# Will this change to a Trainium2 kernel pass its check?

The kernel runs 3 model parts in a row (electra, cnx2, lstm) on the 8 cores of one Trainium2 chip. It is written with Tile and Bass and kept as a source tree under src/, which a build step joins into one file. The check builds it, runs it in the instruction-level simulator with the race detector on, and compares the outputs with a reference. The source before the change passes.

## The change

~~~diff
--- a/src/common/map.py
+++ b/src/common/map.py
@@ -5,7 +5,7 @@
 def place(a):
     small = a.stack(0, constants.PLAN + cnx2.CONSTS + cnx2.SHARED + lstm.CONSTS)
     weights = a.stack(small, electra.WEIGHTS)
-    assert a.stack(small, lstm.MLP) <= weights
+    assert a.stack(small, lstm.MLP + lstm.POST_ROWS) <= weights
     kept = a.stack(weights, electra.KEPT + cnx2.MAIL + cnx2.KEPT)
     state = a.stack(kept, lstm.STATE)
     bridge = a.stack(state, electra.CONSTS + electra.BRIDGE)
--- a/src/common/stream.py
+++ b/src/common/stream.py
@@ -8,7 +8,7 @@
         self.env, self.at, self.used, self.own = env, 0, {}, 0
         self.ring = [env.tc.alloc_semaphore(f"load{i}") for i in range(RING)]
     def enter(self):
-        self.used = {}
+        self.used, self.here = {}, {}
     def issue(self, s, loads, queue=None, gate=None):
         eng, marks = queue or self.env.nc.sync, []
         if gate:
@@ -29,5 +29,9 @@
             self.start(s, self.env.nc.gpsimd, load, self.env.tc.alloc_semaphore(f"pload{self.own}"), LOADED)
     def start(self, s, eng, load, sem, count):
         eng.dma_start(out=load.dst, in_=load.src).then_inc(sem, LOADED)
+        self.here.setdefault(load.name, []).append((sem, count))
         s.done_at.setdefault((sem, count), []).append(self.env.arena[load.name][:])
+    def hold(self, engine, name):
+        for sem, count in self.here.get(name, []):
+            engine.wait_ge(sem, count)
 
--- a/src/electra/back.py
+++ b/src/electra/back.py
@@ -101,9 +101,9 @@
     a, nc = env.arena, env.nc
     with section(env, "e_back") as s:
         marks, residual = mix_out(env, s)
+        for b in range(2):
+            prepare.cols(env, s, b, (3, b))
         hid = up(env, s, marks)
-        for b in range(2):
-            prepare.cols(env, s, b, (2, b))
         prepare.diagonals(env, s, 0, 0, 7)
         prepare.fold_down(env, s, 0)
         marks, y0 = down(env, s, hid, residual)
--- a/src/electra/front.py
+++ b/src/electra/front.py
@@ -71,11 +71,11 @@
     mix = a["e_mixT"]
     with section(env, "e_attend") as s:
         pe, act, dve, pool = s.pe, s.act, s.dve, s.pool
-        mail = Mail(env, "e_mix")
+        mail = env.mix_mail = Mail(env, "e_mix")
         s.lines(mail.arrived, mail.sent)
         nc.gpsimd.memset(mix[:, 0:HALO], 0.0)
         zeros = pool(nc.gpsimd.memset(mix[:, A_AT - HALO - 2:A_AT], 0.0))
-        scored, expd, normed, turned, copied, mixed, kept = {}, {}, {}, {}, {}, {}, {}
+        scored, peaked, expd, normed, turned, copied, mixed, kept = ({} for _ in range(8))
         def scores(n):
             sc, t = a.banks[n % 2], ORDER[n]
             if n >= 2:
@@ -83,20 +83,20 @@
             for i in range(2):
                 mm = nc.tensor.matmul(sc[:, i, 0:320], lhsT=a["e_qT"][:, 128 * t:128 * t + 128], rhs=a["e_kT"][:, 320 * i:320 * i + 320], start=True, stop=True)
             scored[n] = pe(mm)
+        def peak(n):
+            pe.hold(nc.vector, scored[n])
+            peaked[n] = dve(nc.vector.tensor_reduce(out=a["e_max"][:, n:n + 1], in_=a.banks[n % 2][:, :, 0:320], axis=mybir.AxisListType.XY, op=Op.max, negate=True))
         def soften(n):
-            sc, p, t = a.banks[n % 2], a["e_p"][:, n % 2, :], ORDER[n]
-            pe.hold(nc.vector, scored[n])
-            m = dve(nc.vector.tensor_reduce(out=a["e_max"][:, t:t + 1], in_=sc[:, :, 0:320], axis=mybir.AxisListType.XY, op=Op.max, negate=True))
-            dve.hold(nc.scalar, m)
+            dve.hold(nc.scalar, peaked[n])
             if n >= 2:
                 pe.hold(nc.scalar, turned[n - 2])
-            expd[n] = act(nc.scalar.activation(p.rearrange("p (i c) -> p i c", i=2), sc[:, :, 0:320], Act.Exp, bias=a["e_max"][:, t:t + 1], accum_out=a["e_sum"][:, t:t + 1]))
+            expd[n] = act(nc.scalar.activation(a["e_p"][:, n % 2, :].rearrange("p (i c) -> p i c", i=2), a.banks[n % 2][:, :, 0:320], Act.Exp,
+                                               bias=a["e_max"][:, n:n + 1], accum_out=a["e_sum"][:, n:n + 1]))
         def normalize(n):
-            p, t = a["e_p"][:, n % 2, :], ORDER[n]
+            p, total = a["e_p"][:, n % 2, :], a["e_sum"][:, n:n + 1]
             act.hold(nc.vector, expd[n])
-            r = dve(nc.vector.reciprocal(a["e_sum"][:, t:t + 1], a["e_sum"][:, t:t + 1]))
-            dve.hold(nc.vector, r)
-            normed[n] = dve(nc.vector.tensor_scalar_mul(p, p, a["e_sum"][:, t:t + 1]))
+            dve.hold(nc.vector, dve(nc.vector.reciprocal(total, total)))
+            normed[n] = dve(nc.vector.tensor_scalar_mul(p, p, total))
         def turn(n):
             p, pt, ps = a["e_p"][:, n % 2, :], a["e_pT"][:, n % 2, :, :], a.banks[2][:, n % 2, :].bitcast(BF16)
             dve.hold(nc.tensor, normed[n])
@@ -122,15 +122,19 @@
             kept[n] = dve(nc.vector.tensor_scalar(out=mix[:, at:at + 128], in0=mx, scalar1=a["e_bv32"][:], scalar2=None, op0=Op.add))
         scores(0)
         scores(1)
+        peak(0)
         soften(0)
+        peak(1)
         for n in range(TILES + 1):
             if n + 1 < TILES:
                 soften(n + 1)
+            if n + 2 < TILES:
+                scores(n + 2)
             if n < TILES:
                 normalize(n)
                 turn(n)
             if n + 2 < TILES:
-                scores(n + 2)
+                peak(n + 2)
             if n:
                 combine(n - 1)
             if n == 3:
--- a/src/electra/loads.py
+++ b/src/electra/loads.py
@@ -23,8 +23,9 @@
            Load("e_res", res[WIN - HALO:WIN, :], x[bass.ds((pid * B_ROWS + 304) % 640, HALO), :]),
            Load("e_res", res[WIN:KEEP, :], x[bass.ds(pid * A_ROWS, A_ROWS), :])]
     up = ins["electra_w_up"].rearrange("(k p) c -> p k c", p=128)
-    down = ins["electra_w_down"].rearrange("(k p) c -> p k c", p=128)
     out += [Load("e_wup", a["e_wup"][:, :, 1024 * h:1024 * h + 1024], up[:, :, 1024 * h:1024 * h + 1024]) for h in range(2)]
-    out += [Load("e_wdown", a["e_wdown"][:, 8 * h:8 * h + 8, :], down[:, 8 * h:8 * h + 8, :]) for h in range(2)]
     return out
+def third(env):
+    a, down = env.arena, env.ins["electra_w_down"].rearrange("(k p) c -> p k c", p=128)
+    return [Load("e_wdown", a["e_wdown"][:, 8 * h:8 * h + 8, :], down[:, 8 * h:8 * h + 8, :]) for h in range(2)]
 
--- a/src/lstm/layer.py
+++ b/src/lstm/layer.py
@@ -1,14 +1,14 @@
 from src.common.lines import section
 from src.common.exchange import Mail
-from src.lstm import prepare, rows
+from src.lstm import loads, prepare, rows
 from src.lstm.config import GROUP, STEPS
 from src.lstm.post import Post
 from src.lstm.recur import Recurrence
 PLAN = {
-    4: ["0.project"], 5: ["0.share_x", "0.stats"], 6: ["0.turn"], 7: ["0.up"], 8: ["0.down", "1.project"],
-    9: ["0.share_parts", "1.share_x", "1.stats"], 10: ["0.total", "1.turn"], 11: ["0.share_out", "1.up"],
+    4: ["0.project"], 5: ["0.share_x", "0.stats"], 6: ["0.turn"], 8: ["1.project"], 9: ["1.share_x", "1.stats"], 10: ["1.turn"], 11: ["0.up"],
 }
-TAIL = ["1.down", "2.project", "1.share_parts", "2.share_x", "2.stats", "2.turn", "2.up", "1.total", "1.share_out", "2.down", "2.share_parts", "2.total", "2.share_out"]
+TAIL = ["2.project", "0.down", "2.share_x", "0.share_parts", "1.up", "2.stats", "2.turn", "1.down", "1.share_parts", "2.up", "0.total", "2.down", "2.share_parts",
+        "0.share_out", "1.total", "1.share_out", "2.total", "2.share_out"]
 SENDS = ("share_x", "share_parts", "share_out")
 def run(env):
     state = [Mail(env, f"l_h{i}") for i in range(2)]
@@ -23,6 +23,7 @@
             for p in posts:
                 p.enter(s)
             rec = Recurrence(env, s, state)
+            rec.loads = env.lstm_loads = env.lstm_loads if q else loads.mlp(env)
             for i in range(GROUP * q, GROUP * q + GROUP):
                 step(env, s, rec, posts, i)
             rec.close()
@@ -55,6 +56,9 @@
             rec.mails[(i - 1) % 2].arrived.hold(e, rec.arrived[i])
     if i:
         posts[(i - 1) // GROUP].keep(i - 1)
+        n = 4 if len(rec.loads) > 7 else 1
+        gate = (rec.mails[(i - 1) % 2].arrived, rec.arrived[i]) if i in rec.arrived else None
+        env.stream.issue(s, [rec.loads.pop(0) for _ in range(min(n, len(rec.loads)))], gate=gate)
     for name in names:
         if name.split(".")[1] in SENDS:
             stage(posts, name)
@@ -70,10 +74,10 @@
             stage(posts, name)
     if i in (0, 1, 2):
         rows.turn(env, s, i)
-    if i == 3:
+    if i == 8:
         prepare.mlp_bias(env, s)
-    if i in (4, 5, 6):
-        posts[0].mark("wmup", s.pool, prepare.mlp_gain(env, s, range(4 * (i - 4), 4 * (i - 3))))
+    if i in (8, 9, 10):
+        posts[0].mark("wmup", s.pool, prepare.mlp_gain(env, s, range(4 * (i - 8), 4 * (i - 7))))
     if i in (1, 2, 7):
         g = {1: 0, 2: 1, 7: 2}[i]
         s.act.hold(nc.gpsimd, s.act.n)
--- a/src/lstm/loads.py
+++ b/src/lstm/loads.py
@@ -10,18 +10,21 @@
     return out + [Load("l_bin", a["l_bin"][:], b_in.partition_broadcast(128))]
 def w_in(env):
     src = env.ins["lstm_w_in"].rearrange("(k p) (g u) -> p k g u", p=128, g=4)[:, :, :, bass.ds(env.pid["sp"] * UNITS, UNITS)]
-    return [Load("l_win", env.arena["l_win"][:, :, g, :], src[:, :, g, :]) for g in range(4)]
+    return [Load("l_win", env.arena["l_win"][:, 6 * h:6 * h + 6, g, :], src[:, 6 * h:6 * h + 6, g, :]) for g in range(4) for h in range(2)]
 def w_back(env):
     src = env.ins["lstm_w_back"].rearrange("(r s q) (g u) -> r g q s u", r=8, s=SLOTS, q=16, g=4)[:, :, :, :, bass.ds(env.pid["sp"] * UNITS, UNITS)]
     return [Load("l_wback", env.arena["l_wback"][16 * r:16 * r + 16, :, g, :], src[r, g]) for r in range(8) for g in range(4)]
-def mlp(env):
+def mlp_small(env):
     a, ins = env.arena, env.ins
     out = columns.loads(env, "l_stage", [ins[f"lstm_{n}"] for n in ("g_m", "b_m", "b_mup")])
     out += [Load("l_bo", a["l_bo"][:], ins["lstm_b_o"].partition_broadcast(128)), Load("l_bmd", a["l_bmd"][:], ins["lstm_b_mdown"].partition_broadcast(128))]
+    return out
+def mlp(env):
+    a, ins = env.arena, env.ins
     wo = ins["lstm_w_o"].rearrange("(r s q) c -> r q s c", r=8, s=SLOTS, q=16)
-    out += [Load("l_wo", a["l_wo"][16 * r:16 * r + 16, :, :], wo[r]) for r in range(8)]
+    out = [Load("l_wo", a["l_wo"][16 * r:16 * r + 16, :, :], wo[r]) for r in range(8)]
     up = ins["lstm_w_mup"].rearrange("(k p) c -> p k c", p=128)
-    out += [Load("l_wmup", a["l_wmup"][:, 6 * h:6 * h + 6, :], up[:, 6 * h:6 * h + 6, :]) for h in range(2)]
+    out += [Load("l_wmup", a["l_wmup"][:, 3 * h:3 * h + 3, :], up[:, 3 * h:3 * h + 3, :]) for h in range(4)]
     down = ins["lstm_w_mdown"].rearrange("(m p) c -> p m c", p=128)
-    return out + [Load("l_wmdown", a["l_wmdown"][:], down)]
+    return out + [Load("l_wmdown", a["l_wmdown"][:, m, :], down[:, m, :]) for m in range(3)]
 
--- a/src/lstm/plan.py
+++ b/src/lstm/plan.py
@@ -11,9 +11,12 @@
     ("l_if", (128, 2, 2 * V), F32), ("l_o", (128, 2, V), F32), ("l_gc", (128, 2 * V), F32), ("l_m", (128, 2 * V), F32), ("l_tc", (128, V), F32),
     ("l_h", (128, V), BF16), ("l_hs", (V, 2, 128), BF16),
 ]
+POST_ROWS = [
+    ("l_y1r", (128, 3, 768), BF16), ("l_tr", (128, SLOTS, ROWS), BF16), ("l_xall", (128, 2, 8, UNITS), BF16), ("l_nT", (128, 2, SLOTS, ROWS), BF16),
+]
 POST = [
-    ("l_y1r", (128, 3, 768), BF16), ("l_tr", (128, SLOTS, ROWS), BF16), ("l_xres", (128, 2, UNITS), F32), ("l_xo", (128, 2, UNITS), F32), ("l_xs", (128, UNITS), BF16),
-    ("l_xall", (128, 8, UNITS), BF16), ("l_stats", (128, 24), F32), ("l_mv", (128, 8), F32), ("l_nx", (128, H), BF16), ("l_nT", (128, SLOTS, ROWS), BF16),
+    ("l_xres", (128, 2, UNITS), F32), ("l_xo", (128, 3, UNITS), F32), ("l_xs", (128, UNITS), BF16),
+    ("l_stats", (128, 24), F32), ("l_mv", (128, 2, 8), F32), ("l_nx", (128, H), BF16),
     ("l_hid", (128, 3, ROWS), BF16), ("l_psend", (128, H), BF16), ("l_precv", (128, 2, 8, UNITS), BF16),
     ("l_own", (128, UNITS), BF16), ("l_out", (128, 3, 8, UNITS), BF16),
 ]
--- a/src/lstm/post.py
+++ b/src/lstm/post.py
@@ -35,7 +35,7 @@
         self.s.done(self.s.pool, self.s.pool.n, "l_y1r", "l_bo", "l_xres")
     def project(self):
         a, nc, s, g = self.a, self.nc, self.s, self.g
-        ps, xo = s.take((2, 0))[:, 0:UNITS], a["l_xo"][:, g % 2, :]
+        ps, xo = s.take((2, 0))[:, 0:UNITS], a["l_xo"][:, g, :]
         self.hold("kept", nc.tensor)
         for c in range(SLOTS):
             mm = nc.tensor.matmul(ps, lhsT=a["l_tr"][:, c, :], rhs=a["l_wo"][:, weight_slot(c), :], start=c == 0, stop=c == SLOTS - 1)
@@ -55,33 +55,33 @@
         s.done(s.pool, s.pool.n, "l_xo", "l_xs", "l_bmd")
     def share_x(self):
         self.hold("xs", self.nc.gpsimd)
-        m = self.x_mail.send(self.env, self.a["l_xall"][:], self.a["l_xs"][:], "repeat", "R p f -> S p R f")
+        m = self.x_mail.send(self.env, self.a["l_xall"][:, self.g % 2, :, :], self.a["l_xs"][:], "repeat", "R p f -> S p R f")
         self.mark("xall", self.x_mail.arrived, m)
         self.s.done(self.x_mail.arrived, m, "l_xall")
         self.mark("x_sent", self.x_mail.sent, self.x_mail.sent.n)
         self.s.done(self.x_mail.sent, self.x_mail.sent.n, "l_xs")
     def stats(self):
         a, nc, s = self.a, self.nc, self.s
-        x = a["l_xall"][:].rearrange("p r f -> p (r f)")
+        x, mv = a["l_xall"][:, self.g % 2, :, :].rearrange("p r f -> p (r f)"), a["l_mv"][:, self.g % 2, :]
         self.hold("xall", nc.vector)
         for i in range(3):
             norm.row_chunk_stats(self.env, s, a["l_stats"][:], i, x[:, 512 * i:512 * i + 512])
-        m = norm.row_scale(self.env, s, a["l_stats"][:], 3, a["l_mv"][:], EPS, root="pool")
+        m = norm.row_scale(self.env, s, a["l_stats"][:], 3, mv, EPS, root="pool")
         self.mark("scale", s.pool, m)
         s.done(s.dve, s.dve.n, "l_xall", "l_stats", "l_mv")
         s.done(s.pool, m, "l_mv", "half")
     def turn(self):
         a, nc, s = self.a, self.nc, self.s
-        x = a["l_xall"][:].rearrange("p r f -> p (r f)")
+        x, mv = a["l_xall"][:, self.g % 2, :, :].rearrange("p r f -> p (r f)"), a["l_mv"][:, self.g % 2, :]
         self.hold("scale", nc.vector)
         for h in range(2):
-            m = norm.row_normal(self.env, s, a["l_nx"][:, 768 * h:768 * h + 768], x[:, 768 * h:768 * h + 768], a["l_mv"][:])
+            m = norm.row_normal(self.env, s, a["l_nx"][:, 768 * h:768 * h + 768], x[:, 768 * h:768 * h + 768], mv)
             s.dve.hold(nc.tensor, m)
             ps = s.take((2, h)).bitcast(BF16)
             for c in range(6):
                 mm = nc.tensor.transpose(ps[:, 128 * c:128 * c + 128], a["l_nx"][:, 768 * h + 128 * c:768 * h + 128 * c + 128], a["ident"][:])
             m = s.pe(mm)
-            out, src = a["l_nT"][:, 6 * h:6 * h + 6, :], ps[:, 0:768].rearrange("p (c r) -> p c r", c=6)
+            out, src = a["l_nT"][:, self.g % 2, 6 * h:6 * h + 6, :], ps[:, 0:768].rearrange("p (c r) -> p c r", c=6)
             if h == 0:
                 s.pe.hold(nc.scalar, m)
                 self.mark("nT0", s.act, s.act(nc.scalar.activation(out, src, Act.Copy)))
@@ -100,7 +100,7 @@
         for m in ms:
             ps = s.take((3, 0))[:, ROWS * m:ROWS * m + ROWS]
             for k in range(SLOTS):
-                mm = nc.tensor.matmul(ps, lhsT=a["l_wmup"][:, k, 128 * m:128 * m + 128], rhs=a["l_nT"][:, k, :], start=k == 0, stop=k == SLOTS - 1)
+                mm = nc.tensor.matmul(ps, lhsT=a["l_wmup"][:, k, 128 * m:128 * m + 128], rhs=a["l_nT"][:, self.g % 2, k, :], start=k == 0, stop=k == SLOTS - 1)
             s.pe.hold(nc.scalar, s.pe(mm))
             self.mark("hid", s.act, s.act(nc.scalar.activation(a["l_hid"][:, m, :], ps, Act.Relu, bias=a["l_bmup"][:, m:m + 1])))
             s.give((3, 0), s.act, s.act.n)
@@ -109,6 +109,7 @@
     def down(self, ns=range(3)):
         a, nc, s = self.a, self.nc, self.s
         self.hold("hid", nc.tensor)
+        self.env.stream.hold(nc.tensor, "l_wmdown")
         for e in (nc.scalar, nc.vector):
             self.hold_sent("p_sent", e)
         for n in ns:
@@ -147,7 +148,7 @@
         s.pe.hold(nc.vector, m)
         self.hold("xo", nc.vector)
         self.hold_sent("o_sent", nc.vector)
-        self.mark("own", s.dve, s.dve(nc.vector.tensor_tensor(out=a["l_own"][:], in0=ps, in1=a["l_xo"][:, g % 2, :], op=Op.add)))
+        self.mark("own", s.dve, s.dve(nc.vector.tensor_tensor(out=a["l_own"][:], in0=ps, in1=a["l_xo"][:, g, :], op=Op.add)))
         s.give((3, 0), s.dve, s.dve.n)
         s.done(s.pe, m, "l_precv", "ident", a.banks[3][:])
         s.done(s.dve, s.dve.n, "l_own", "l_xo", a.banks[3][:])
--- a/src/lstm/recur.py
+++ b/src/lstm/recur.py
@@ -60,9 +60,9 @@
         dst = a["l_hT"][:, i + 1, :].rearrange("p (k f) -> p k f", k=3)
         self.arrived[i + 1] = mail.send(env, dst, hs, "repeat", "R (k q) f -> S (R q) k f", k=3, q=16)
     def close(self):
-        s, banks = self.s, [b[:] for b in self.env.arena.banks]
+        s, banks = self.s, [b[:] for b in self.env.arena.banks[0:2]]
         s.done(s.pe, s.pe.n, "l_hT", "l_wback", "l_win", "y1t", "l_bin", "part", "l_h", "ident", *banks)
-        s.done(s.act, s.act.n, "l_if", "l_o", "l_gc", "l_tc", *banks)
+        s.done(s.act, s.act.n, "l_if", "l_o", "l_gc", "l_tc", banks[0])
         s.done(s.dve, s.dve.n, "l_if", "l_o", "l_gc", "l_m", "l_tc", "l_h", "l_hs", *banks)
         for mail in self.mails:
             if mail.arrived.n:
--- a/src/schedule.py
+++ b/src/schedule.py
@@ -18,19 +18,17 @@
     exchange.hello(env)
     env.read_core_index()
     with section(env, "stream_e") as s:
-        env.stream.issue_pool(s, eloads.rows(env) + columns.loads(env, "e_stage", eloads.vectors(env)))
+        env.stream.issue_pool(s, eloads.rows(env) + columns.loads(env, "e_stage", eloads.vectors(env)) + cloads.small(env, 0) + cloads.small(env, 1))
         env.stream.issue(s, eloads.second(env))
-    with section(env, "stream_c") as s:
-        for b in range(2):
-            env.stream.issue(s, cloads.small(env, b) + cloads.weights(env, b))
-        env.stream.issue(s, lloads.initial(env) + lloads.w_in(env) + lloads.w_back(env))
     front.transpose_x(env)
     front.project(env)
     front.attend(env)
     front.columns_of(env)
+    with section(env, "stream_c") as s:
+        env.stream.issue(s, eloads.third(env) + cloads.weights(env, 0) + cloads.weights(env, 1), gate=(env.mix_mail.arrived, 0))
     back.run(env)
-    with section(env, "stream1") as s:
-        env.stream.issue(s, lloads.mlp(env))
+    with section(env, "stream_l") as s:
+        env.stream.issue(s, lloads.initial(env) + lloads.mlp_small(env) + lloads.w_in(env) + lloads.w_back(env))
     cnx2.run_block(env, 0)
     back.store(env)
     cnx2.run_block(env, 1)
~~~

## Review

The diff splits POST into POST_ROWS and POST, doubles l_xall, l_nT and l_mv by group parity, and reorders PLAN and TAIL in src/lstm/layer.py so that groups overlap. Reading src/lstm/post.py around those hunks: which waits guard each post tile, and which of l_hid, l_psend, l_precv, l_own and l_out are indexed by group?

~~~text
$ cat -n src/lstm/post.py | sed -n '1,80p'
1	from concourse import bass, mybir
2	from concourse.alu_op_type import AluOpType as Op
3	from src.common import norm
4	from src.common.arena import BF16
5	from src.common.exchange import Mail
6	from src.lstm.config import BATCH, EPS, H, ROWS, SLOTS, UNITS, weight_slot
7	Act = mybir.ActivationFunctionType
8	class Post:
9	    def __init__(self, env, g, before):
10	        self.env, self.g, self.a, self.nc, self.before = env, g, env.arena, env.nc, before
11	        self.x_mail, self.p_mail, self.o_mail = (Mail(env, f"l_{n}{g}") for n in ("x", "p", "o"))
12	        self.marks, self.s = {}, None
13	    def enter(self, s):
14	        self.s, self.marks = s, {}
15	        for m in (self.x_mail, self.p_mail, self.o_mail):
16	            s.lines(m.arrived, m.sent)
17	    def mark(self, key, line, m):
18	        self.marks[key] = (line, m)
19	    def hold(self, key, engine):
20	        if key in self.marks:
21	            line, m = self.marks[key]
22	            line.hold(engine, m)
23	    def hold_sent(self, key, engine):
24	        if self.before:
25	            self.before.hold(key, engine)
26	    def keep(self, step):
27	        a, i = self.a, step % 4
28	        src = a["l_hT"][:, step + 1, :].rearrange("p (c b) -> p c b", b=BATCH)
29	        self.mark("kept", self.s.dve, self.s.dve(self.nc.vector.tensor_copy(out=a["l_tr"][:, :, BATCH * i:BATCH * i + BATCH], in_=src)))
30	        self.s.done(self.s.dve, self.s.dve.n, "l_tr", "l_hT")
31	    def residual(self):
32	        a, g = self.a, self.g
33	        src = a["l_y1r"][:, g, bass.ds(self.env.pid["pool"] % 4 * UNITS, UNITS)]
34	        self.mark("xres", self.s.pool, self.s.pool(self.nc.gpsimd.tensor_tensor(out=a["l_xres"][:, g % 2, :], in0=src, in1=a["l_bo"][:], op=Op.add)))
35	        self.s.done(self.s.pool, self.s.pool.n, "l_y1r", "l_bo", "l_xres")
36	    def project(self):
37	        a, nc, s, g = self.a, self.nc, self.s, self.g
38	        ps, xo = s.take((2, 0))[:, 0:UNITS], a["l_xo"][:, g % 2, :]
39	        self.hold("kept", nc.tensor)
40	        for c in range(SLOTS):
41	            mm = nc.tensor.matmul(ps, lhsT=a["l_tr"][:, c, :], rhs=a["l_wo"][:, weight_slot(c), :], start=c == 0, stop=c == SLOTS - 1)
42	        m = s.pe(mm)
43	        s.pe.hold(nc.vector, m)
44	        self.hold("xres", nc.vector)
45	        x = s.dve(nc.vector.tensor_tensor(out=xo, in0=ps, in1=a["l_xres"][:, g % 2, :], op=Op.add))
46	        s.give((2, 0), s.dve, x)
47	        s.dve.hold(nc.gpsimd, x)
48	        self.hold_sent("x_sent", nc.gpsimd)
49	        c = s.pool(nc.gpsimd.tensor_copy(out=a["l_xs"][:], in_=xo))
50	        self.mark("xs", s.pool, c)
51	        s.pool.hold(nc.gpsimd, c)
52	        self.mark("xo", s.pool, s.pool(nc.gpsimd.tensor_tensor(out=xo, in0=xo, in1=a["l_bmd"][:], op=Op.add)))
53	        s.done(s.pe, m, "l_tr", "l_wo", a.banks[2][:])
54	        s.done(s.dve, x, "l_xres", "l_xo", a.banks[2][:])
55	        s.done(s.pool, s.pool.n, "l_xo", "l_xs", "l_bmd")
56	    def share_x(self):
57	        self.hold("xs", self.nc.gpsimd)
58	        m = self.x_mail.send(self.env, self.a["l_xall"][:], self.a["l_xs"][:], "repeat", "R p f -> S p R f")
59	        self.mark("xall", self.x_mail.arrived, m)
60	        self.s.done(self.x_mail.arrived, m, "l_xall")
61	        self.mark("x_sent", self.x_mail.sent, self.x_mail.sent.n)
62	        self.s.done(self.x_mail.sent, self.x_mail.sent.n, "l_xs")
63	    def stats(self):
64	        a, nc, s = self.a, self.nc, self.s
65	        x = a["l_xall"][:].rearrange("p r f -> p (r f)")
66	        self.hold("xall", nc.vector)
67	        for i in range(3):
68	            norm.row_chunk_stats(self.env, s, a["l_stats"][:], i, x[:, 512 * i:512 * i + 512])
69	        m = norm.row_scale(self.env, s, a["l_stats"][:], 3, a["l_mv"][:], EPS, root="pool")
70	        self.mark("scale", s.pool, m)
71	        s.done(s.dve, s.dve.n, "l_xall", "l_stats", "l_mv")
72	        s.done(s.pool, m, "l_mv", "half")
73	    def turn(self):
74	        a, nc, s = self.a, self.nc, self.s
75	        x = a["l_xall"][:].rearrange("p r f -> p (r f)")
76	        self.hold("scale", nc.vector)
77	        for h in range(2):
78	            m = norm.row_normal(self.env, s, a["l_nx"][:, 768 * h:768 * h + 768], x[:, 768 * h:768 * h + 768], a["l_mv"][:])
79	            s.dve.hold(nc.tensor, m)
80	            ps = s.take((2, h)).bitcast(BF16)
~~~

Lines 1 to 80 show that enter empties the marks, that l_tr, l_xs and l_stats have one copy, that l_xo was indexed by g % 2, and that hold_sent asks the previous post. The copies of l_hid, l_psend, l_precv, l_own and l_out are not shown there. Reading on: how do up, down, share_parts, total and share_out index and guard those tiles?

~~~text
$ cat -n src/lstm/post.py | sed -n '80,159p'
80	            ps = s.take((2, h)).bitcast(BF16)
81	            for c in range(6):
82	                mm = nc.tensor.transpose(ps[:, 128 * c:128 * c + 128], a["l_nx"][:, 768 * h + 128 * c:768 * h + 128 * c + 128], a["ident"][:])
83	            m = s.pe(mm)
84	            out, src = a["l_nT"][:, 6 * h:6 * h + 6, :], ps[:, 0:768].rearrange("p (c r) -> p c r", c=6)
85	            if h == 0:
86	                s.pe.hold(nc.scalar, m)
87	                self.mark("nT0", s.act, s.act(nc.scalar.activation(out, src, Act.Copy)))
88	                s.give((2, 0), s.act, s.act.n)
89	            else:
90	                s.pe.hold(nc.vector, m)
91	                self.mark("nT1", s.dve, s.dve(nc.vector.tensor_copy(out=out, in_=src)))
92	                s.give((2, 1), s.dve, s.dve.n)
93	        s.done(s.pe, s.pe.n, "l_nx", "ident", a.banks[2][:])
94	        s.done(s.act, s.act.n, "l_nT", a.banks[2][:])
95	        s.done(s.dve, s.dve.n, "l_nT", "l_nx", "l_mv", "l_xall", a.banks[2][:])
96	    def up(self, ms=range(3)):
97	        a, nc, s = self.a, self.nc, self.s
98	        for key in ("nT0", "nT1", "wmup"):
99	            self.hold(key, nc.tensor)
100	        for m in ms:
101	            ps = s.take((3, 0))[:, ROWS * m:ROWS * m + ROWS]
102	            for k in range(SLOTS):
103	                mm = nc.tensor.matmul(ps, lhsT=a["l_wmup"][:, k, 128 * m:128 * m + 128], rhs=a["l_nT"][:, k, :], start=k == 0, stop=k == SLOTS - 1)
104	            s.pe.hold(nc.scalar, s.pe(mm))
105	            self.mark("hid", s.act, s.act(nc.scalar.activation(a["l_hid"][:, m, :], ps, Act.Relu, bias=a["l_bmup"][:, m:m + 1])))
106	            s.give((3, 0), s.act, s.act.n)
107	        s.done(s.pe, s.pe.n, "l_nT", "l_wmup", a.banks[3][:])
108	        s.done(s.act, s.act.n, "l_hid", "l_bmup", a.banks[3][:])
109	    def down(self, ns=range(3)):
110	        a, nc, s = self.a, self.nc, self.s
111	        self.hold("hid", nc.tensor)
112	        for e in (nc.scalar, nc.vector):
113	            self.hold_sent("p_sent", e)
114	        for n in ns:
115	            bank = ((3, 1), (2, 0), (2, 1))[n]
116	            ps = s.take(bank)
117	            for m in range(3):
118	                mm = nc.tensor.matmul(ps, lhsT=a["l_hid"][:, m, :], rhs=a["l_wmdown"][:, m, 512 * n:512 * n + 512], start=m == 0, stop=m == 2)
119	            m = s.pe(mm)
120	            out = a["l_psend"][:, 512 * n:512 * n + 512]
121	            if n == 1:
122	                s.pe.hold(nc.scalar, m)
123	                self.mark(f"part{n}", s.act, s.act(nc.scalar.activation(out, ps, Act.Copy)))
124	                s.give(bank, s.act, s.act.n)
125	            else:
126	                s.pe.hold(nc.vector, m)
127	                self.mark(f"part{n}", s.dve, s.dve(nc.vector.tensor_copy(out=out, in_=ps)))
128	                s.give(bank, s.dve, s.dve.n)
129	        s.done(s.pe, s.pe.n, "l_hid", "l_wmdown", a.banks[2][:], a.banks[3][:])
130	        s.done(s.act, s.act.n, "l_psend", a.banks[2][:])
131	        s.done(s.dve, s.dve.n, "l_psend", a.banks[2][:], a.banks[3][:])
132	    def share_parts(self):
133	        for n in range(3):
134	            self.hold(f"part{n}", self.nc.gpsimd)
135	        m = self.p_mail.send(self.env, self.a["l_precv"][:, self.g % 2, :, :], self.a["l_psend"][:], "rearrange", "R p (S f) -> S p R f")
136	        self.mark("precv", self.p_mail.arrived, m)
137	        self.s.done(self.p_mail.arrived, m, "l_precv")
138	        self.mark("p_sent", self.p_mail.sent, self.p_mail.sent.n)
139	        self.s.done(self.p_mail.sent, self.p_mail.sent.n, "l_psend")
140	    def total(self):
141	        a, nc, s, g = self.a, self.nc, self.s, self.g
142	        ps = s.take((3, 0))[:, 0:UNITS]
143	        self.hold("precv", nc.tensor)
144	        for r in range(8):
145	            mm = nc.tensor.matmul(ps, lhsT=a["ident"][:], rhs=a["l_precv"][:, g % 2, r, :], start=r == 0, stop=r == 7)
146	        m = s.pe(mm)
147	        s.pe.hold(nc.vector, m)
148	        self.hold("xo", nc.vector)
149	        self.hold_sent("o_sent", nc.vector)
150	        self.mark("own", s.dve, s.dve(nc.vector.tensor_tensor(out=a["l_own"][:], in0=ps, in1=a["l_xo"][:, g % 2, :], op=Op.add)))
151	        s.give((3, 0), s.dve, s.dve.n)
152	        s.done(s.pe, m, "l_precv", "ident", a.banks[3][:])
153	        s.done(s.dve, s.dve.n, "l_own", "l_xo", a.banks[3][:])
154	    def share_out(self):
155	        self.hold("own", self.nc.gpsimd)
156	        m = self.o_mail.send(self.env, self.a["l_out"][:, self.g, :, :], self.a["l_own"][:], "repeat", "R p f -> S p R f")
157	        self.s.done(self.o_mail.arrived, m, "l_out")
158	        self.mark("o_sent", self.o_mail.sent, self.o_mail.sent.n)
159	        self.s.done(self.o_mail.sent, self.o_mail.sent.n, "l_own")
~~~

Lines 135 and 145 show two l_precv copies by g % 2, while l_hid, l_psend and l_own have one. Open hazards: 2.share_parts landing on another core's slot 0 before its 0.total; tiles in the former electra weights; load counts behind the new stream hold; the shorter done lists in recur.py; the electra reordering. Opening Mail, imported from src.common.exchange: does send wait for the receiver's readers?

~~~text
$ cat -n src/common/exchange.py | sed -n '1,60p'
1	from src.common.lines import Line, section
2	ARRIVED = 16
3	class Mail:
4	    def __init__(self, env, name):
5	        self.arrived = Line(env.tc, f"{name}_in", ARRIVED, fresh=True)
6	        self.sent = Line(env.tc, f"{name}_out", env.nc.gpsimd.remote_dma_broadcast_local_sem_inc)
7	    def send(self, env, dst, src, kind, pattern, **sizes):
8	        env.nc.gpsimd.remote_dma_broadcast_einops(dst, src, self.arrived.sem, self.sent.sem, sizes=sizes or None, **{kind: pattern})
9	        self.arrived.n += ARRIVED
10	        self.sent.n += self.sent.step
11	        return self.arrived.n
12	def hello(env):
13	    a = env.arena
14	    with section(env, "hello") as s:
15	        mail = Mail(env, "hello")
16	        s.lines(mail.arrived, mail.sent)
17	        m = mail.send(env, a["hello"][:].rearrange("p (r f) -> p r f", f=1), a["half"][0:1, 0:1], "repeat", "R p f -> S p R f")
18	        s.done(mail.arrived, m, "hello")
19	        s.done(mail.sent, mail.sent.n, "half")
~~~

In exchange.py lines 7 to 11 send queues the broadcast, increments arrived and sent, and holds nothing for a receiver's readers, so another wait must order a receiver's 0.total before a peer's 2.share_parts. Opening src/lstm/layer.py: where do PLAN and TAIL run within a step, which section covers steps 8 to 11 and TAIL, and do hidden-state messages stand between them?

~~~text
$ cat -n src/lstm/layer.py | sed -n '1,80p'
1	from src.common.lines import section
2	from src.common.exchange import Mail
3	from src.lstm import prepare, rows
4	from src.lstm.config import GROUP, STEPS
5	from src.lstm.post import Post
6	from src.lstm.recur import Recurrence
7	PLAN = {
8	    4: ["0.project"], 5: ["0.share_x", "0.stats"], 6: ["0.turn"], 7: ["0.up"], 8: ["0.down", "1.project"],
9	    9: ["0.share_parts", "1.share_x", "1.stats"], 10: ["0.total", "1.turn"], 11: ["0.share_out", "1.up"],
10	}
11	TAIL = ["1.down", "2.project", "1.share_parts", "2.share_x", "2.stats", "2.turn", "2.up", "1.total", "1.share_out", "2.down", "2.share_parts", "2.total", "2.share_out"]
12	SENDS = ("share_x", "share_parts", "share_out")
13	def run(env):
14	    state = [Mail(env, f"l_h{i}") for i in range(2)]
15	    posts = [None]
16	    for g in range(3):
17	        posts.append(Post(env, g, posts[-1]))
18	    posts = posts[1:]
19	    for q in range(3):
20	        with section(env, f"lstm{q}") as s:
21	            for m in state:
22	                s.lines(m.arrived, m.sent)
23	            for p in posts:
24	                p.enter(s)
25	            rec = Recurrence(env, s, state)
26	            for i in range(GROUP * q, GROUP * q + GROUP):
27	                step(env, s, rec, posts, i)
28	            rec.close()
29	        if q == 0:
30	            rows.store(env)
31	    with section(env, "lstm_tail") as s:
32	        for p in posts:
33	            p.enter(s)
34	        posts[2].keep(STEPS - 1)
35	        for name in TAIL:
36	            stage(posts, name)
37	    for p in posts:
38	        p.store()
39	def stage(posts, name):
40	    g, what = name.split(".")
41	    getattr(posts[int(g)], what)()
42	def step(env, s, rec, posts, i):
43	    nc, names, rest = env.nc, PLAN.get(i, []), []
44	    if i == 0:
45	        first, rest = rows.gather(env, s)
46	        rec.bias(0)
47	        rec.gates_h(0, stop=False)
48	        for line, m in first:
49	            line.hold(nc.tensor, m)
50	        rec.ready = s.pe(rec.gates_x(0, stop=True))
51	    else:
52	        rec.gates_h(i)
53	    if i in rec.arrived:
54	        for e in (nc.vector, nc.gpsimd):
55	            rec.mails[(i - 1) % 2].arrived.hold(e, rec.arrived[i])
56	    if i:
57	        posts[(i - 1) // GROUP].keep(i - 1)
58	    for name in names:
59	        if name.split(".")[1] in SENDS:
60	            stage(posts, name)
61	    rec.cell(i)
62	    for line, m in rest:
63	        line.hold(nc.tensor, m)
64	    if i + 1 < STEPS:
65	        rec.bias(i + 1)
66	        rec.gates_x(i + 1)
67	    rec.share(i)
68	    for name in names:
69	        if name.split(".")[1] not in SENDS:
70	            stage(posts, name)
71	    if i in (0, 1, 2):
72	        rows.turn(env, s, i)
73	    if i == 3:
74	        prepare.mlp_bias(env, s)
75	    if i in (4, 5, 6):
76	        posts[0].mark("wmup", s.pool, prepare.mlp_gain(env, s, range(4 * (i - 4), 4 * (i - 3))))
77	    if i in (1, 2, 7):
78	        g = {1: 0, 2: 1, 7: 2}[i]
79	        s.act.hold(nc.gpsimd, s.act.n)
80	        posts[g].residual()
~~~

Lines 31 to 36 make TAIL its own section after step 11, with no hidden-state message inside it; before the change 0.total ran at step 10. So the peer's 2.share_parts against 0.total stays open. Opening src/common/lines.py, imported at line 1: what does a section wait for at its start and end, and is any of that between cores?

~~~text
$ cat -n src/common/lines.py | sed -n '1,80p'
1	from contextlib import contextmanager
2	class Line:
3	    def __init__(self, tc, name, step=1, fresh=False):
4	        self.sem, self.step, self.n, self.name = tc.alloc_semaphore(name, fresh=fresh), step, 0, name
5	    def __call__(self, inst):
6	        inst.then_inc(self.sem, self.step)
7	        self.n += self.step
8	        return self.n
9	    def hold(self, engine, mark):
10	        engine.wait_ge(self.sem, mark)
11	class Section:
12	    def __init__(self, env, done):
13	        self.env, self.done_at = env, done
14	        self.pe, self.act, self.dve, self.pool = env.lines
15	        self.used = list(env.lines)
16	        self.credit = {}
17	    def give(self, bank, line, mark):
18	        self.credit[bank] = (line, mark)
19	    def take(self, bank):
20	        if bank in self.credit:
21	            line, mark = self.credit[bank]
22	            line.hold(self.env.nc.tensor, mark)
23	        return self.env.arena.banks[bank[0]][:, bank[1], :]
24	    def lines(self, *more):
25	        for line in more:
26	            line.n = 0
27	            self.used.append(line)
28	        return more if len(more) > 1 else more[0]
29	    def done(self, line, mark, *names):
30	        whole = [self.env.arena[n][:] if isinstance(n, str) else self.env.arena.pair_of(n) for n in names]
31	        self.done_at.setdefault((line.sem, mark), []).extend(whole)
32	@contextmanager
33	def section(env, name):
34	    for line in env.lines:
35	        line.n = 0
36	    env.stream.enter()
37	    done = {}
38	    with env.tc.tile_critical(name=name, done=done):
39	        sec = Section(env, done)
40	        yield sec
41	        for line in sec.used:
42	            if line.n:
43	                done.setdefault((line.sem, line.n), [])
~~~

Lines 31 to 43 of lines.py show that a section hands Tile semaphore marks, those of arrivals from other cores included; nothing there tells another core that a read has finished. The change also shortens the bank lists that close in src/lstm/recur.py gives. Reading that file: which engine reads or writes which bank, so that the shortened lists still name each use, and after which matmuls is a hidden state sent?

~~~text
$ cat -n src/lstm/recur.py | sed -n '1,75p'
1	from concourse import mybir
2	from concourse.alu_op_type import AluOpType as Op
3	from src.common.arena import BF16
4	from src.lstm.config import BATCH, CT, SLOTS, V, weight_slot
5	Act = mybir.ActivationFunctionType
6	G = 4 * V
7	class Recurrence:
8	    def __init__(self, env, s, mails):
9	        self.env, self.s, self.mails = env, s, mails
10	        self.read, self.arrived, self.copied, self.updated, self.tanhed = {}, {}, {}, {}, {}
11	    def bank(self, i):
12	        return self.env.arena.banks[0][:, i % 2, 0:G]
13	    def gates(self, i, lhs, w, slots, start=False, stop=False):
14	        ps = self.bank(i)
15	        for c in range(slots):
16	            for j in range(CT):
17	                mm = self.env.nc.tensor.matmul(ps[BATCH * j:BATCH * j + BATCH, :].rearrange("p (g v) -> p g v", g=4), lhsT=lhs(c),
18	                                               rhs=w(c)[:, :, V * j:V * j + V], start=start and c == 0, stop=stop and c == slots - 1)
19	        return mm
20	    def bias(self, i):
21	        a = self.env.arena
22	        if i - 2 in self.read:
23	            self.s.act.hold(self.env.nc.tensor, self.read[i - 2])
24	        return self.gates(i, lambda c: a["part"][:], lambda c: a["l_bin"][:], 1, start=True)
25	    def gates_x(self, i, stop=False):
26	        a = self.env.arena
27	        return self.gates(i, lambda c: a["y1t"][:, c % 6, BATCH * i:BATCH * i + BATCH], lambda c: a["l_win"][:, c, :, :], SLOTS, stop=stop)
28	    def gates_h(self, i, stop=True):
29	        a, nc = self.env.arena, self.env.nc
30	        if i in self.arrived:
31	            self.mails[(i - 1) % 2].arrived.hold(nc.tensor, self.arrived[i])
32	        mm = self.gates(i, lambda c: a["l_hT"][:, i, BATCH * c:BATCH * c + BATCH], lambda c: a["l_wback"][:, weight_slot(c), :, :], SLOTS, stop=stop)
33	        self.ready = self.s.pe(mm) if stop else None
34	    def cell(self, i):
35	        env, s, nc, a = self.env, self.s, self.env.nc, self.env.arena
36	        ps, gc, m2 = self.bank(i), a["l_gc"], a["l_m"]
37	        iff, o = a["l_if"][:, i % 2, :], a["l_o"][:, i % 2, :]
38	        s.pe.hold(nc.scalar, self.ready)
39	        s.act(nc.scalar.activation(gc[:, 0:V], ps[:, 2 * V:3 * V], Act.Tanh))
40	        m = s.act(nc.scalar.activation(iff, ps[:, 0:2 * V], Act.Sigmoid))
41	        s.act.hold(nc.vector, m)
42	        p = s.dve(nc.vector.tensor_tensor(out=m2[:], in0=iff, in1=gc[:], op=Op.mult))
43	        self.read[i] = s.act(nc.scalar.activation(o, ps[:, 3 * V:4 * V], Act.Sigmoid))
44	        s.dve.hold(nc.vector, p)
45	        u = s.dve(nc.vector.tensor_tensor(out=gc[:, V:2 * V], in0=m2[:, 0:V], in1=m2[:, V:2 * V], op=Op.add))
46	        s.dve.hold(nc.scalar, u)
47	        t = s.act(nc.scalar.activation(a["l_tc"][:], gc[:, V:2 * V], Act.Tanh))
48	        s.act.hold(nc.vector, t)
49	        self.updated[i] = s.dve(nc.vector.tensor_tensor(out=a["l_h"][:], in0=o, in1=a["l_tc"][:], op=Op.mult))
50	    def share(self, i):
51	        env, s, nc, a = self.env, self.s, self.env.nc, self.env.arena
52	        pt, hs, mail = a.banks[1][0:V, i % 2, :].bitcast(BF16)[:, 0:128], a["l_hs"][:, i % 2, :], self.mails[i % 2]
53	        s.dve.hold(nc.tensor, self.updated[i])
54	        m = s.pe(nc.tensor.transpose(pt, a["l_h"][:], a["ident"][:]))
55	        s.pe.hold(nc.vector, m)
56	        if i - 2 in self.copied:
57	            mail.sent.hold(nc.vector, mail.sent.n)
58	        self.copied[i] = s.dve(nc.vector.tensor_copy(out=hs, in_=pt))
59	        s.dve.hold(nc.gpsimd, self.copied[i])
60	        dst = a["l_hT"][:, i + 1, :].rearrange("p (k f) -> p k f", k=3)
61	        self.arrived[i + 1] = mail.send(env, dst, hs, "repeat", "R (k q) f -> S (R q) k f", k=3, q=16)
62	    def close(self):
63	        s, banks = self.s, [b[:] for b in self.env.arena.banks]
64	        s.done(s.pe, s.pe.n, "l_hT", "l_wback", "l_win", "y1t", "l_bin", "part", "l_h", "ident", *banks)
65	        s.done(s.act, s.act.n, "l_if", "l_o", "l_gc", "l_tc", *banks)
66	        s.done(s.dve, s.dve.n, "l_if", "l_o", "l_gc", "l_m", "l_tc", "l_h", "l_hs", *banks)
67	        for mail in self.mails:
68	            if mail.arrived.n:
69	                s.done(mail.arrived, mail.arrived.n, "l_hT")
70	                s.done(mail.sent, mail.sent.n, "l_hs")
~~~

Lines 12 to 18, 39 to 43 and 52 to 58 of recur.py show ACT reading bank 0, DVE bank 1 and PE writing both, so the shortened lists fit Recurrence itself; lines 55 to 61 send each state after earlier PE work. Helpers in the same sections may have leaned on banks 2 and 3. Over src/: which lines take banks, and which mark them done?

~~~text
$ grep -rnE 'take\(|banks\[[23]\]|pair_of|def cols|prepare\.cols|columns\.(cols|turn)' src
src/electra/front.py:15:        m = columns.turn(env, s, "e_stage", 16, spare, "col_a")
src/electra/front.py:47:        ps = a.banks[2]
src/electra/front.py:52:        pv = a.banks[3][:, 0, :]
src/electra/front.py:67:        s.done(dve, dve.n, "e_bqk", "e_bqk32", "e_bv", "e_bv32", "e_qT", "e_v", a.banks[2][:], a.banks[3][:])
src/electra/front.py:68:        s.done(act, act.n, "e_kT", "e_bqk32", a.banks[2][:])
src/electra/front.py:101:            p, pt, ps = a["e_p"][:, n % 2, :], a["e_pT"][:, n % 2, :, :], a.banks[2][:, n % 2, :].bitcast(BF16)
src/electra/front.py:113:            pt, mx, t = a["e_pT"][:, n % 2, :, :], a.banks[3][0:64, n % 2, 0:128], ORDER[n]
src/electra/front.py:146:        s.done(dve, dve.n, "e_max", "e_sum", "e_bv32", "e_mixT", a.banks[3][:])
src/electra/front.py:147:        s.done(act, act.n, "e_pT", "e_p", a.banks[2][:], a.banks[0][:], a.banks[1][:])
src/electra/back.py:106:            prepare.cols(env, s, b, (2, b))
src/cnx2/layer.py:37:        folded = prepare.fold_up(env, s, b, a.banks[3][:, 1, :])
src/cnx2/layer.py:45:            lstm.initial(env, s, a.banks[3][:, 0, :], (s.act, gelu))
src/cnx2/conv.py:28:    total = a.banks[2][:, 1, PAD:PAD + OWN]
src/cnx2/conv.py:37:    squares = a.banks[2][:, 0, PAD:PAD + OWN]
src/cnx2/finish.py:15:    ps = a.banks[3][:, h, 0:PART]
src/cnx2/ffn.py:41:    ps, den, sc = a.banks[3][:, 1, 0:24], a["c_den"], a["c_scale"]
src/cnx2/prepare.py:5:def cols(env, s, b, bank):
src/cnx2/prepare.py:7:    held, bank = bank, s.take(bank)
src/cnx2/prepare.py:10:    m = columns.turn(env, s, f"c_stage{b}", COLS, bank, f"c_col{b}", f"c_colb{b}")
src/common/arena.py:26:    def pair_of(self, ap):
src/common/lines.py:19:    def take(self, bank):
src/common/lines.py:30:        whole = [self.env.arena[n][:] if isinstance(n, str) else self.env.arena.pair_of(n) for n in names]
src/lstm/rows.py:22:    ps = s.take((2, t % 2)).bitcast(BF16)
src/lstm/rows.py:29:    s.done(s.pe, m, "y1t", "ident", a.banks[2][:])
src/lstm/rows.py:30:    s.done(s.act, c, "l_y1r", a.banks[2][:])
src/lstm/prepare.py:22:    bank = s.take((3, 1))
src/lstm/prepare.py:23:    m = columns.turn(env, s, "l_stage", 27, bank, "l_col", "l_colb")
src/lstm/post.py:38:        ps, xo = s.take((2, 0))[:, 0:UNITS], a["l_xo"][:, g % 2, :]
src/lstm/post.py:53:        s.done(s.pe, m, "l_tr", "l_wo", a.banks[2][:])
src/lstm/post.py:54:        s.done(s.dve, x, "l_xres", "l_xo", a.banks[2][:])
src/lstm/post.py:80:            ps = s.take((2, h)).bitcast(BF16)
src/lstm/post.py:93:        s.done(s.pe, s.pe.n, "l_nx", "ident", a.banks[2][:])
src/lstm/post.py:94:        s.done(s.act, s.act.n, "l_nT", a.banks[2][:])
src/lstm/post.py:95:        s.done(s.dve, s.dve.n, "l_nT", "l_nx", "l_mv", "l_xall", a.banks[2][:])
src/lstm/post.py:101:            ps = s.take((3, 0))[:, ROWS * m:ROWS * m + ROWS]
src/lstm/post.py:107:        s.done(s.pe, s.pe.n, "l_nT", "l_wmup", a.banks[3][:])
src/lstm/post.py:108:        s.done(s.act, s.act.n, "l_hid", "l_bmup", a.banks[3][:])
src/lstm/post.py:116:            ps = s.take(bank)
src/lstm/post.py:129:        s.done(s.pe, s.pe.n, "l_hid", "l_wmdown", a.banks[2][:], a.banks[3][:])
src/lstm/post.py:130:        s.done(s.act, s.act.n, "l_psend", a.banks[2][:])
(44 lines in all)
~~~

The grep shows rows.py lines 29 and 30 marking bank 2 themselves, and prepare.py line 22 taking bank (3, 1). A new hazard: mlp_bias moves from step 3 to step 8, sharing a section with mlp_gain and 0.up, no longer an earlier one. Reading src/lstm/prepare.py: does each reader of the turned columns and of l_bmup wait for its writer, and is bank 3 marked done?

~~~text
$ cat -n src/lstm/prepare.py | sed -n '1,60p'
1	from src.common import columns, fold
2	from src.common.arena import BF16
3	from src.lstm.config import BATCH, CT, SLOTS, V, weight_slot
4	def initial(env, s, bank, free):
5	    nc, a = env.nc, env.arena
6	    free[0].hold(nc.tensor, free[1])
7	    ps, h0 = bank.bitcast(BF16), a["l_h0p"][:].rearrange("b (s c) -> b s c", s=SLOTS)
8	    m = s.pool(nc.gpsimd.tensor_copy(out=h0.rearrange("b s (r q) -> b s r q", r=8), in_=a["l_h0"][:].rearrange("b (r s q) -> b s r q", r=8, q=16)))
9	    s.done(s.pool, m, "l_h0", "l_h0p")
10	    s.pool.hold(nc.tensor, m)
11	    for c in range(SLOTS):
12	        mm = nc.tensor.transpose(ps[:, BATCH * c:BATCH * c + BATCH], h0[:, weight_slot(c), :], a["ident"][0:BATCH, 0:BATCH])
13	    m = s.pe(mm)
14	    s.pe.hold(nc.vector, m)
15	    s.dve(nc.vector.tensor_copy(out=a["l_hT"][:, 0, :], in_=ps[:, 0:SLOTS * BATCH]))
16	    last = s.dve(nc.vector.tensor_copy(out=a["l_gc"][:, V:2 * V], in_=a["l_c0"][:]))
17	    s.done(s.pe, m, "l_h0p", "ident", bank)
18	    s.done(s.dve, last, "l_hT", "l_gc", "l_c0", bank)
19	    return last
20	def mlp_bias(env, s):
21	    nc, a, col = env.nc, env.arena, env.arena["l_col"]
22	    bank = s.take((3, 1))
23	    m = columns.turn(env, s, "l_stage", 27, bank, "l_col", "l_colb")
24	    s.dve.hold(nc.tensor, m)
25	    s.dve.hold(nc.vector, m)
26	    m = fold.bias(env, s, a["l_wmup"], SLOTS, 3, a["l_colb"][:, 12:24], col[:, 24:27], a["l_bmup"][:], bank)
27	    s.give((3, 1), s.dve, m)
28	    s.done(s.pe, s.pe.n, "l_stage", "ident", "l_wmup", "l_colb", bank)
29	    s.done(s.dve, m, "l_bmup", "l_col", "l_colb", bank)
30	    s.dve.hold(nc.gpsimd, m)
31	def mlp_gain(env, s, ks):
32	    m = fold.gain(env, s, env.arena["l_wmup"], env.arena["l_col"], ks, s.pool)
33	    s.done(s.pool, m, "l_wmup", "l_col")
34	    return m
~~~

Lines 24 to 30 of prepare.py order the bias before the gain on Pool, up holds the gain mark, and line 29 marks bank 3, so the move to step 8 is safe on those lines. Still open: the load counts. Reading src/common/stream.py, changed by the diff: how do issue, its gate and the ring semaphores count, and which marks would the new hold in down find in TAIL?

~~~text
$ cat -n src/common/stream.py | sed -n '1,33p'
1	RING = 12
2	LOADED = 16
3	class Load:
4	    def __init__(self, name, dst, src):
5	        self.name, self.dst, self.src = name, dst, src
6	class Stream:
7	    def __init__(self, env):
8	        self.env, self.at, self.used, self.own = env, 0, {}, 0
9	        self.ring = [env.tc.alloc_semaphore(f"load{i}") for i in range(RING)]
10	    def enter(self):
11	        self.used = {}
12	    def issue(self, s, loads, queue=None, gate=None):
13	        eng, marks = queue or self.env.nc.sync, []
14	        if gate:
15	            gate[0].hold(eng, gate[1])
16	        for load in loads:
17	            slot = self.at % RING
18	            self.at += 1
19	            sem, n = self.ring[slot], self.used.get(slot, 0)
20	            if n:
21	                eng.wait_ge(sem, LOADED * n)
22	            self.start(s, eng, load, sem, LOADED * (n + 1))
23	            self.used[slot] = n + 1
24	            marks.append((sem, LOADED * (n + 1)))
25	        return marks
26	    def issue_pool(self, s, loads):
27	        for load in loads:
28	            self.own += 1
29	            self.start(s, self.env.nc.gpsimd, load, self.env.tc.alloc_semaphore(f"pload{self.own}"), LOADED)
30	    def start(self, s, eng, load, sem, count):
31	        eng.dma_start(out=load.dst, in_=load.src).then_inc(sem, LOADED)
32	        s.done_at.setdefault((sem, count), []).append(self.env.arena[load.name][:])
~~~

Lines 12 to 25 of stream.py count each ring slot inside a section and wait before reuse; TAIL issues no load, so the hold finds no mark there, and section marks at line 32 must cover l_wmdown, likely so. Heaviest and still open is l_precv across cores. In docs/: what does the race detector compare for remote writes, and which events order two cores?

~~~text
$ grep -rnE '[Rr]ace detect|races?\b.*(core|remote)|remote.*(race|order)|happens.before|vector clock' docs
(library or docs, not printed)
~~~

The grep's output was not printed, so no comparison rule for remote writes was read. Still open is the memory: POST_ROWS now lies in the region of electra.WEIGHTS. Reading src/common/map.py from the first hunk: which other lists share that region, and do POST tiles, l_precv included, share bytes with earlier ones?

~~~text
$ cat -n src/common/map.py | sed -n '1,40p'
1	from src.cnx2 import plan as cnx2
2	from src.common import constants
3	from src.electra import plan as electra
4	from src.lstm import plan as lstm
5	def place(a):
6	    small = a.stack(0, constants.PLAN + cnx2.CONSTS + cnx2.SHARED + lstm.CONSTS)
7	    weights = a.stack(small, electra.WEIGHTS)
8	    assert a.stack(small, lstm.MLP) <= weights
9	    kept = a.stack(weights, electra.KEPT + cnx2.MAIL + cnx2.KEPT)
10	    state = a.stack(kept, lstm.STATE)
11	    bridge = a.stack(state, electra.CONSTS + electra.BRIDGE)
12	    work = max(a.stack(bridge, electra.FRONT), a.stack(bridge, electra.BACK), a.stack(state, cnx2.WORK))
13	    cweights = a.stack(work, cnx2.WEIGHTS)
14	    assert a.stack(work, lstm.POST) <= cweights
15	    end = a.stack(cweights, lstm.RECUR)
16	    print("arena:", a.base, small, weights, kept, state, bridge, work, cweights, end)
~~~

Lines 8 to 14 of map.py place lstm.MLP over electra.WEIGHTS and POST over cnx2.WEIGHTS; the assert bounds of the longer list were not computed, and the first remote write to l_xall comes at step 5. The hunk in src/electra/back.py moves prepare.cols ahead of up, to banks (3, b). Reading it: does mix_out or up use bank 3 without a wait?

~~~text
$ cat -n src/electra/back.py | sed -n '28,107p'
28	    ready = pool(nc.gpsimd.tensor_tensor(out=x1[:], in0=a["e_res"][:], in1=vec[:, 0, :], op=Op.add))
29	    bias = pool(nc.gpsimd.tensor_tensor(out=a["e_bias"][:], in0=vec[:, 2, :], in1=vec[:, 3, :], op=Op.add))
30	    parts = []
31	    for half in range(2):
32	        ps = a.banks[0][0:KEEP, half, 0:HALF]
33	        for h in range(HEADS):
34	            mm = nc.tensor.matmul(ps, lhsT=a["e_mixR"][:, h, :], rhs=a["e_wo"][:, h, HALF * half:HALF * half + HALF], start=h == 0, stop=h == HEADS - 1)
35	        parts.append((ps, pe(mm)))
36	    marks = rows_norm(env, s, parts, x1, lambda: pool.hold(nc.vector, ready))
37	    s.dve.hold(nc.gpsimd, marks[-1])
38	    m = pool(nc.gpsimd.tensor_tensor(out=x1[:], in0=a["e_nx"][:], in1=vec[:, 1, :], op=Op.mult))
39	    pool.hold(nc.gpsimd, m)
40	    return marks, pool(nc.gpsimd.tensor_tensor(out=x1[:], in0=x1[:], in1=a["e_bias"][:], op=Op.add))
41	def up(env, s, marks):
42	    nc, a, ident, col, pe, act, dve = env.nc, env.arena, env.arena["ident"], env.arena["col_a"], s.pe, s.act, s.dve
43	    evac = []
44	    for k in range(4):
45	        ps = a.banks[1 + k // 2][:, k % 2, :].bitcast(BF16)[:, 0:KEEP]
46	        dve.hold(nc.tensor, marks[k])
47	        m = pe(nc.tensor.transpose(ps, a["e_nx"][:, 128 * k:128 * k + 128], ident[0:KEEP, 0:KEEP]))
48	        if k % 2:
49	            pe.hold(nc.scalar, m)
50	            evac.append((act, act(nc.scalar.activation(a["e_nT"][:, k, :], ps, Act.Identity, bias=col[:, 4 + k:5 + k], scale=col[:, k:k + 1]))))
51	        else:
52	            pe.hold(nc.vector, m)
53	            evac.append((dve, dve(nc.vector.tensor_scalar(out=a["e_nT"][:, k, :], in0=ps, scalar1=col[:, k:k + 1], scalar2=col[:, 4 + k:5 + k], op0=Op.mult, op1=Op.add))))
54	    tables.warm(env, s, Act.Gelu_apprx_tanh)
55	    for line, m in evac:
56	        line.hold(nc.tensor, m)
57	    done = []
58	    for g in range(4):
59	        bank = a.banks[(3, 3, 1, 1)[g]][:, g % 2, :]
60	        for i in range(GROUP):
61	            m, ps = GROUP * g + i, bank[:, 128 * i:128 * i + KEEP]
62	            nc.tensor.matmul(ps, lhsT=a["e_brow"][:, 128 * m:128 * m + 128], rhs=a["ones"][:, 0:KEEP], start=True, stop=False)
63	            for k in range(4):
64	                mm = nc.tensor.matmul(ps, lhsT=a["e_wup"][:, k, 128 * m:128 * m + 128], rhs=a["e_nT"][:, k, :], start=False, stop=k == 3)
65	        mark = pe(mm)
66	        pe.hold(nc.scalar, mark)
67	        src = bank.rearrange("p (i c) -> p i c", i=GROUP)[:, :, 0:KEEP]
68	        done.append(act(nc.scalar.activation(a["e_hid"][:, GROUP * g:GROUP * g + GROUP, :], src, Act.Gelu_apprx_tanh)))
69	    tables.warm(env, s, Act.Sqrt)
70	    return done
71	def down(env, s, hid, residual):
72	    nc, a, vec, pe, pool = env.nc, env.arena, env.arena["e_vec"], s.pe, s.pool
73	    parts = []
74	    for half in range(2):
75	        ps = a.banks[0][0:KEEP, half, 0:HALF]
76	        for k in range(16):
77	            if half == 0 and k % GROUP == 0:
78	                s.act.hold(nc.tensor, hid[k // GROUP])
79	            mm = nc.tensor.matmul(ps, lhsT=a["e_hid"][:, k, :], rhs=a["e_wdown"][:, k, HALF * half:HALF * half + HALF], start=k == 0, stop=k == 15)
80	        parts.append((ps, pe(mm)))
81	    marks = rows_norm(env, s, parts, a["e_x1"], lambda: pool.hold(nc.vector, residual))
82	    s.dve.hold(nc.gpsimd, marks[-1])
83	    m = pool(nc.gpsimd.tensor_tensor(out=a["e_y0"][:], in0=a["e_nx"][:], in1=vec[:, 4, :], op=Op.mult))
84	    pool.hold(nc.gpsimd, m)
85	    y0 = pool(nc.gpsimd.tensor_tensor(out=a["e_y0"][:], in0=a["e_y0"][:], in1=vec[:, 5, :], op=Op.add))
86	    return marks, y0
87	def turn(env, s, marks):
88	    nc, a, ident, col, pe, act, dve = env.nc, env.arena, env.arena["ident"], env.arena["col_a"], s.pe, s.act, s.dve
89	    for k in range(4):
90	        ps = a.banks[1 + k // 2][:, k % 2, :].bitcast(BF16)[:, 0:WIN]
91	        dve.hold(nc.tensor, marks[k])
92	        m = pe(nc.tensor.transpose(ps, a["e_nx"][0:WIN, 128 * k:128 * k + 128], ident[0:WIN, 0:WIN]))
93	        out = a["c_xb"][:, k, :]
94	        if k % 2:
95	            pe.hold(nc.scalar, m)
96	            act(nc.scalar.activation(out, ps, Act.Identity, bias=col[:, 12 + k:13 + k], scale=col[:, 8 + k:9 + k]))
97	        else:
98	            pe.hold(nc.vector, m)
99	            dve(nc.vector.tensor_scalar(out=out, in0=ps, scalar1=col[:, 8 + k:9 + k], scalar2=col[:, 12 + k:13 + k], op0=Op.mult, op1=Op.add))
100	def run(env):
101	    a, nc = env.arena, env.nc
102	    with section(env, "e_back") as s:
103	        marks, residual = mix_out(env, s)
104	        hid = up(env, s, marks)
105	        for b in range(2):
106	            prepare.cols(env, s, b, (2, b))
107	        prepare.diagonals(env, s, 0, 0, 7)
~~~

Lines 54 to 68 of back.py show PE waiting for up's DVE and ACT evacuations, queued after the moved prepare.cols, before it writes bank 3; this covers the drain of cols if DVE or ACT does it, a body that was not read. Remaining question for the check: does 2.share_parts race with a peer's 0.total on l_precv slot 0?

## Verdict

1. The change moves 0.down, 0.share_parts and 0.total into TAIL. It doubles l_xall and l_nT and gives l_xo three copies instead of two, but l_precv keeps two slots chosen by g % 2 (post.py 135, 145), so groups 0 and 2 share slot 0.
2. Before, 0.total ran at step 10. Its PE reads preceded that core's step 11 state transpose and send (recur.py 50-61), which peers needed before 2.project and hence before 2.share_parts.
3. Now TAIL follows the last state message (layer.py 31-36). Core A's 2.share_parts waits for its own 2.down, whose l_hid goes back to core B's 2.share_x; ahead of it on PE, A's own 0.total waits for B's 0.share_parts. B queues both before its own 0.total. B's 1.share_parts is also earlier and is read only by A's later 1.total. Mail.send has no receiver handshake (exchange.py 7-11), and a section tells no sender that a read has finished. A's write to B's slot 0 is unordered with B's 0.total reads: this likely fires.
4. Closed: l_psend and l_own by hold_sent; l_hid by PE order; mlp_bias before mlp_gain by prepare.py 24-30, and before 0.up since up holds the gain mark; Recurrence's shortened bank lists by recur.py 12-18, 39-43, 52-58.
5. Open, weighed lower: the prepare.cols body ahead of up, the gate of 0 in stream_c, the size assert in map.py, and Tile's treatment of l_wmdown marks. The detector's cross-core rule was not read; a report is likely.

Forecast: data race.

## The check

~~~text
tile_stack_electra_cnx2_lstm.py: 35 modules, 1454 lines
E   concourse.bass_interp.WorkerRaceCondition: Worker process crashed during simulation: 1 (exit code 1), 2 (exit code 1), 3 (exit code 1), 4 (exit code 1), 5 (exit code 1), 6 (exit code 1), 7 (exit code 1), 8 (exit code 1)
E   Worker 1 raised bass_rust.RaceCondition: Multi-core race on timed_kernel/l_precv_217: prior op issued by core 7, current op issued by core 7 (detected on core 0)
E   WRITE(timed_kernel/l_precv_217) without proper synchronization with prior op WRITE(timed_kernel/l_precv_217) that updates l_p0_in to 6, but this WRITE only waited on l_p0_in >= 0.
E   Prior Instruction I-3477 :  PL RemoteDMABroadcastHostgenTriggerAnt wait:S[dve]>=231 out=[dt.bfloat16@timed_kernel/l_precv_217_set:[[3072, 128], [1, 1536]]] in=[dt.bfloat16@timed_kernel/l_psend_216_set:[[1536, 128], [1, 1536]]] contiguous_bytes=384 remote_sem=182 remote_sem_name=l_p0_in local_sem_update=SyncUpdate(sync_type='semaphore', id=183, ant_name='l_p0_out', update_mode='sem-add-imm', update_value=16, update_reg=None) src_stride_d=384 src_stride_i=262144 src_stride_j=0 dst_stride_s=384 dst_stride_i=262144 dst_stride_j=0 dim_i=128 dim_j=1 dst_shared=False cce=0 cce_dtype=0 replica_group_size=8 port_peer_only=False  layer=timed_kernel
E   Current Instruction I-3664 :  PL RemoteDMABroadcastHostgenTriggerAnt wait:S[dve]>=244 out=[dt.bfloat16@timed_kernel/l_precv_217_set:[[3072, 128], [1, 1536]]] in=[dt.bfloat16@timed_kernel/l_psend_216_set:[[1536, 128], [1, 1536]]] contiguous_bytes=384 remote_sem=194 remote_sem_name=l_p2_in local_sem_update=SyncUpdate(sync_type='semaphore', id=195, ant_name='l_p2_out', update_mode='sem-add-imm', update_value=16, update_reg=None) src_stride_d=384 src_stride_i=262144 src_stride_j=0 dst_stride_s=384 dst_stride_i=262144 dst_stride_j=0 dim_i=128 dim_j=1 dst_shared=False cce=0 cce_dtype=0 replica_group_size=8 port_peer_only=False  layer=timed_kernel
E   Prior WRITE AP: PhysicalAccessPattern(ap=[[3072, 128], [1, 192]], offset=1344, dtype=dt.bfloat16, dynamic_ap_info=None, memref='timed_kernel/l_precv_217', memsetref='timed_kernel/l_precv_217_set', shape_register=None, bass_ap=None)
E   Current WRITE AP: PhysicalAccessPattern(ap=[[3072, 128], [1, 192]], offset=1344, dtype=dt.bfloat16, dynamic_ap_info=None, memref='timed_kernel/l_precv_217', memsetref='timed_kernel/l_precv_217_set', shape_register=None, bass_ap=None)
E   Shadow view of prior WRITE:1838
E   Shadow view of current WRITE:1838
E   Prior Instruction Traceback:
E     File "test_sim_stack_electra_cnx2_lstm.py", line 1161, in test_tile_stack_electra_cnx2_lstm
E       _rtest()
E     File "test_sim_stack_electra_cnx2_lstm.py", line 867, in test_tile_stack_electra_cnx2_lstm
E       _ret = tile_stack_electra_cnx2_lstm_kernel(tc, ins, outs)
E     File "src/main.py:13, in tile_stack_electra_cnx2_lstm_kernel
E       schedule__run(common_env__Env(tc, ins, outs))
E     File "src/schedule.py:35, in schedule__run
E       lstm_layer__run(env)
E     File "src/lstm/layer.py:37, in lstm_layer__run
E       lstm_layer__stage(posts, name)
E     File "src/lstm/layer.py:42, in lstm_layer__stage
E       getattr(posts[int(g)], what)()
E     File "src/lstm/post.py:136, in share_parts
E       m = self.p_mail.send(self.env, self.a["l_precv"][:, self.g % 2, :, :], self.a["l_psend"][:], "rearrange", "R p (S f) -> S p R f")
E     File "src/common/exchange.py:8, in send
E       env.nc.gpsimd.remote_dma_broadcast_einops(dst, src, self.arrived.sem, self.sent.sem, sizes=sizes or None, **{kind: pattern})
E     File "concourse/bass.py", line 830, in remote_dma_broadcast_einops
E   Current Instruction Traceback:
E     File "test_sim_stack_electra_cnx2_lstm.py", line 1161, in test_tile_stack_electra_cnx2_lstm
E       _rtest()
E     File "test_sim_stack_electra_cnx2_lstm.py", line 867, in test_tile_stack_electra_cnx2_lstm
E       _ret = tile_stack_electra_cnx2_lstm_kernel(tc, ins, outs)
E     File "src/main.py:13, in tile_stack_electra_cnx2_lstm_kernel
E       schedule__run(common_env__Env(tc, ins, outs))
E     File "src/schedule.py:35, in schedule__run
E       lstm_layer__run(env)
E     File "src/lstm/layer.py:37, in lstm_layer__run
E       lstm_layer__stage(posts, name)
E     File "src/lstm/layer.py:42, in lstm_layer__stage
...
E       env.nc.gpsimd.remote_dma_broadcast_einops(dst, src, self.arrived.sem, self.sent.sem, sizes=sizes or None, **{kind: pattern})
E     File "concourse/bass.py", line 830, in remote_dma_broadcast_einops
E   (The other workers' errors are in this exception's `raised`, and on stderr.)
1 failed
~~~

## Finding the cause

The check names l_precv, written through l_p0_in and again through l_p2_in by core 7 on core 0, with no order between the writes. A third slot would give each group its own bytes. Over the whole of src/: which lines declare, send to or read l_precv, so that all of them follow the same index?

~~~text
$ grep -rnE l_precv src
src/lstm/plan.py:20:    ("l_hid", (128, 3, ROWS), BF16), ("l_psend", (128, H), BF16), ("l_precv", (128, 2, 8, UNITS), BF16),
src/lstm/post.py:136:        m = self.p_mail.send(self.env, self.a["l_precv"][:, self.g % 2, :, :], self.a["l_psend"][:], "rearrange", "R p (S f) -> S p R f")
src/lstm/post.py:138:        self.s.done(self.p_mail.arrived, m, "l_precv")
src/lstm/post.py:146:            mm = nc.tensor.matmul(ps, lhsT=a["ident"][:], rhs=a["l_precv"][:, g % 2, r, :], start=r == 0, stop=r == 7)
src/lstm/post.py:153:        s.done(s.pe, m, "l_precv", "ident", a.banks[3][:])
~~~

The grep lists all five lines: one declaration, one send, one read and two marks in done, both index uses by g % 2. A third slot enlarges POST, which map.py line 14 bounds by cnx2.WEIGHTS. Reading the plan around the declaration: does the change, by moving tiles out of POST, free enough bytes for a third slot within the former bound?

~~~text
$ cat -n src/lstm/plan.py | sed -n '1,26p'
1	from src.common.arena import BF16, F32
2	from src.lstm.config import BATCH, CT, H, MID, ROWS, SLOTS, STEPS, UNITS, V
3	RECUR = [("l_win", (128, SLOTS, 4, UNITS), BF16), ("l_wback", (128, SLOTS, 4, UNITS), BF16)]
4	MLP = [("l_wmup", (128, SLOTS, MID), BF16), ("l_wmdown", (128, 3, H), BF16), ("l_wo", (128, SLOTS, UNITS), BF16)]
5	CONSTS = [
6	    ("l_bin", (128, 4, UNITS), BF16), ("l_bo", (128, UNITS), BF16), ("l_bmd", (128, UNITS), BF16), ("l_stage", (27, 128), BF16),
7	    ("l_col", (128, 27), F32), ("l_colb", (128, 27), BF16), ("l_bmup", (128, 3), F32),
8	]
9	STATE = [
10	    ("l_h0", (BATCH, H), BF16), ("l_h0p", (BATCH, H), BF16), ("l_c0", (128, V), BF16), ("l_hT", (128, STEPS + 1, SLOTS * BATCH), BF16),
11	    ("l_if", (128, 2, 2 * V), F32), ("l_o", (128, 2, V), F32), ("l_gc", (128, 2 * V), F32), ("l_m", (128, 2 * V), F32), ("l_tc", (128, V), F32),
12	    ("l_h", (128, V), BF16), ("l_hs", (V, 2, 128), BF16),
13	]
14	POST_ROWS = [
15	    ("l_y1r", (128, 3, 768), BF16), ("l_tr", (128, SLOTS, ROWS), BF16), ("l_xall", (128, 2, 8, UNITS), BF16), ("l_nT", (128, 2, SLOTS, ROWS), BF16),
16	]
17	POST = [
18	    ("l_xres", (128, 2, UNITS), F32), ("l_xo", (128, 3, UNITS), F32), ("l_xs", (128, UNITS), BF16),
19	    ("l_stats", (128, 24), F32), ("l_mv", (128, 2, 8), F32), ("l_nx", (128, H), BF16),
20	    ("l_hid", (128, 3, ROWS), BF16), ("l_psend", (128, H), BF16), ("l_precv", (128, 2, 8, UNITS), BF16),
21	    ("l_own", (128, UNITS), BF16), ("l_out", (128, 3, 8, UNITS), BF16),
22	]
~~~

Plan lines 14 to 21 answer yes: l_y1r alone took 3 times 768 times 2 = 4608 bytes a partition out of POST, while a third l_precv slot (8 times 192 times 2 = 3072), the third l_xo (192 times 4 = 768) and the second l_mv (32) add 3872. Does a slot for each group remove the reported race?

The message names two writes by core 7 to the same 192 columns of l_precv on core 0: 0.share_parts, counted on l_p0_in, and 2.share_parts, counted on l_p2_in. post.py line 136 picks the slot by g % 2, so groups 0 and 2 share slot 0. The new TAIL in layer.py puts 0.down, 0.share_parts and 0.total in the last section, where no state message follows. Core 7's 2.down needs core 0's 2.share_x, which core 0 queues before its 0.total has waited on l_p0_in, so nothing tells core 7 that slot 0 was received and read. Before, 0.total ran at step 10 and the state sent at step 11 carried that order. Moving 0.total into TAIL set the race off.

~~~diff
--- a/src/lstm/plan.py
+++ b/src/lstm/plan.py
@@ -17,7 +17,7 @@
 POST = [
     ("l_xres", (128, 2, UNITS), F32), ("l_xo", (128, 3, UNITS), F32), ("l_xs", (128, UNITS), BF16),
     ("l_stats", (128, 24), F32), ("l_mv", (128, 2, 8), F32), ("l_nx", (128, H), BF16),
-    ("l_hid", (128, 3, ROWS), BF16), ("l_psend", (128, H), BF16), ("l_precv", (128, 2, 8, UNITS), BF16),
+    ("l_hid", (128, 3, ROWS), BF16), ("l_psend", (128, H), BF16), ("l_precv", (128, 3, 8, UNITS), BF16),
     ("l_own", (128, UNITS), BF16), ("l_out", (128, 3, 8, UNITS), BF16),
 ]
 
--- a/src/lstm/post.py
+++ b/src/lstm/post.py
@@ -133,7 +133,7 @@
     def share_parts(self):
         for n in range(3):
             self.hold(f"part{n}", self.nc.gpsimd)
-        m = self.p_mail.send(self.env, self.a["l_precv"][:, self.g % 2, :, :], self.a["l_psend"][:], "rearrange", "R p (S f) -> S p R f")
+        m = self.p_mail.send(self.env, self.a["l_precv"][:, self.g, :, :], self.a["l_psend"][:], "rearrange", "R p (S f) -> S p R f")
         self.mark("precv", self.p_mail.arrived, m)
         self.s.done(self.p_mail.arrived, m, "l_precv")
         self.mark("p_sent", self.p_mail.sent, self.p_mail.sent.n)
@@ -143,7 +143,7 @@
         ps = s.take((3, 0))[:, 0:UNITS]
         self.hold("precv", nc.tensor)
         for r in range(8):
-            mm = nc.tensor.matmul(ps, lhsT=a["ident"][:], rhs=a["l_precv"][:, g % 2, r, :], start=r == 0, stop=r == 7)
+            mm = nc.tensor.matmul(ps, lhsT=a["ident"][:], rhs=a["l_precv"][:, g, r, :], start=r == 0, stop=r == 7)
         m = s.pe(mm)
         s.pe.hold(nc.vector, m)
         self.hold("xo", nc.vector)
~~~

Each group's parts land in bytes that no other group writes, so the race on l_precv should disappear. POST stays smaller than before the change, so the bound in map.py should hold. The kernel will likely pass; a further race elsewhere in TAIL would be the likeliest surprise.

~~~text
tile_stack_electra_cnx2_lstm.py: 35 modules, 1454 lines
Relative error of output 0 in the simulator: 4.167e-03
Relative error of output 1 in the simulator: 5.289e-03
Relative error of output 2 in the simulator: 6.185e-03
1 passed
~~~

The fix was run again with one part left out at a time (lines of the changed kernel):
- src/lstm/plan.py:20: needed; without it: E   IndexError: index 2 for dimension 1 is out of range [0, 2) for [128, 2, 8, 192]. Note bass does not support negative indexing.
- src/lstm/post.py:136: needed; without it: E   concourse.bass_interp.WorkerRaceCondition: Worker process crashed during simulation: 1 (exit code 1), 2 (exit code 1), 3 (exit code 1), 4 (exit code 1), 5 (exit code 1), 6 (exit code 1), 7 (exit c
- src/lstm/post.py:146: needed; without it: E   AssertionError: relative error 2.816234e-01 > 2e-2 in output 2

## Why

The change moves 0.share_parts and 0.total into TAIL in src/lstm/layer.py, behind the last hidden-state message, while l_precv keeps two slots chosen by g % 2, so groups 0 and 2 share slot 0. In TAIL, 2.share_x, which a peer's 2.down needs, stands before 0.total. The check raised RaceCondition: core 7's write counted on l_p2_in was not ordered after its write counted on l_p0_in, detected on core 0. The report pairs two writes and does not isolate the read in 0.total. With three slots indexed by g the kernel passed; leaving out the new send index alone brought back a race failure. Two l_precv slots held with 0.total at step 10, ahead of the step 11 state message, and failed with 0.total in TAIL; that TAIL held with one slot per group.

Read before the verdict: src/lstm/post.py:1-80, src/lstm/post.py:80-159, src/common/exchange.py:1-60, src/lstm/layer.py:1-80, src/common/lines.py:1-80, src/lstm/recur.py:1-75, src/lstm/prepare.py:1-60, src/common/stream.py:1-33, src/common/map.py:1-40, src/electra/back.py:28-107.
